# Will this change to a Trainium2 kernel pass its check?

The kernel runs 3 model parts in a row (nomic, lumina, bloom560) on the 8 cores of one Trainium2 chip. It is written with Tile and Bass and kept as a source tree under src/, which a build step joins into one file. The check builds it, runs it in the instruction-level simulator with the race detector on, and compares the outputs with a reference. The source before the change passes.

## The change

~~~diff
--- a/src/lumina/ffn.py
+++ b/src/lumina/ffn.py
@@ -56,7 +56,7 @@
         next(side, None)
     k.t[f"l_hid_free{q % 2}"] = done
     k.section.finish(k.pool, [k.at(f"l_part{q % 2}")], act.now)
-def rows(k, q):
+def rows(k, q, banks=(3, 3)):
     nc, pe, act, dve = k.nc, k.pe, k.act, k.dve
     t0, n = PARTS[q]
     parts, s = k.at(f"l_sum{q}"), k.at("l_s")[:, :, 0 : KB * n]
@@ -70,9 +70,9 @@
     ready = residual(k, q, slice(0, KB), s[:, 0, :], done)[1]
     for half in range(2):
         yield
-        done = turn(k, q, half, 3, ready)
+        done, bank = turn(k, q, half, banks[half], ready), banks[half]
         lane, copy = (act, nc.scalar.copy) if half else (dve, nc.vector.tensor_copy)
-        k.free[3] = lane.do([done], copy, k.at(f"l_rows{q}")[:, 768 * half : 768 * half + 768], k.bank(3, BF)[0:n, 0:768])
+        k.free[bank] = lane.do([done], copy, k.at(f"l_rows{q}")[:, 768 * half : 768 * half + 768], k.bank(bank, BF)[0:n, 0:768])
 def last_rows(k, q):
     nc, pe, act, dve = k.nc, k.pe, k.act, k.dve
     n = PARTS[q][1]
--- a/src/lumina/qkv.py
+++ b/src/lumina/qkv.py
@@ -4,6 +4,7 @@
 from src.common.warm import warm
 from src.lumina.config import EPS, HEADS, KT
 EARLY = 3
+LAG = 3
 def products(k, t, half):
     nc, pe, w = k.nc, k.pe, k.at("l_w")
     b0, z = (0, 2, 6)[t % 3], k.at(f"l_zs{'AB'[half]}")
@@ -38,7 +39,8 @@
     scale = act.do([done, k.t.get(f"l_rs_free{i}")], nc.scalar.activation, rs[:], ln[:], EXP, scale=-0.5)
     raw, a, b = (k.at(f"l_{name}{i}")[:].rearrange("p (h n) e -> p h n e", n=2) for name in ("raw", "ra", "rb"))
     cos, sin = (k.at("l_tabs")[:, n, :, t, :].unsqueeze(1).to_broadcast([128, 3, 2, 64]) for n in range(2))
-    done = rotate(k, raw, a, b, a, cos, sin, k.t[f"l_raw{t}"], k.t.get(f"l_rs_free{i}"))
+    dve.wait(k.t.get(f"l_rs_free{i}"))
+    done = rotate(k, raw, a, b, a, cos, sin, k.t[f"l_raw{t}"], None)
     k.t[f"l_raw_free{i}"] = done
     a, rot = k.at(f"l_ra{i}"), k.at(f"l_rot{i}")
     k.t[f"l_rot{t}"] = k.t[f"l_rs_free{i}"] = pool.do(
@@ -51,19 +53,19 @@
     k.pe.wait(k.t["l_w"], k.t["l_bias"], k.t["l_ones"])
     for t in range(EARLY):
         products(k, t, 0)
-    for t in range(KT + 2):
+    for t in range(KT + LAG):
         if t < KT:
             project_tile(k, t)
             if t == 0:
                 arrived()
-        if t == KT:
+        if t == KT + 1:
             warm(k, 6, 2)
-        if t == KT + 1:
+        if t == KT + 2:
             attention.start(0, 1)
             attention.start(1, 2)
             warm(k, 6, 3)
-        if t > 1:
-            transpose_heads(k, t - 2)
+        if t >= LAG:
+            transpose_heads(k, t - LAG)
         if t < KT:
             rotate_tile(k, t)
 
--- a/src/schedule.py
+++ b/src/schedule.py
@@ -113,11 +113,13 @@
     ffn_part(k, 3, bloom, after(6, l_ffn.rows(k, 2)))
     ex.send("sum3", l_ffn.part(k, 3))
     send_y1(k, ex, 2)
-    ffn_part(k, 4, bloom, drain=bloom, sent="b_part")
+    rows = after(3, l_ffn.rows(k, 3, (3, 4)))
+    ffn_part(k, 4, both(bloom, rows), drain=bloom, sent="b_part")
     ex.send("sum4", l_ffn.part(k, 4))
     ex.send("b_parts", k.at("b_part")[:])
     with section(k, "lumina_rows3", k.act):
-        l_ffn.last_rows(k, 3)
+        for _ in rows:
+            pass
     send_y1(k, ex, 3)
     with section(k, "lumina_rows4"):
         warm(k, 6, 4)
~~~

## Review

The diff raises the delay of transpose_heads in src/lumina/qkv.py from two tiles to three and moves the l_rs_free wait from an argument of rotate to a dve.wait ahead of the call. This look reads the whole of that file: which buffers carry l_rot from rotate_tile to transpose_heads, with what index, and what guards their reuse?

~~~text
$ cat -n src/lumina/qkv.py | sed -n '1,75p'
1	from src.common import heads
2	from src.common.names import ADD, EXP, LN, MUL, SQUARE, X
3	from src.common.rotary import rotate
4	from src.common.warm import warm
5	from src.lumina.config import EPS, HEADS, KT
6	EARLY = 3
7	def products(k, t, half):
8	    nc, pe, w = k.nc, k.pe, k.at("l_w")
9	    b0, z = (0, 2, 6)[t % 3], k.at(f"l_zs{'AB'[half]}")
10	    both = k.bank(b0, n=2)
11	    if half == 0:
12	        pe.wait(k.free[b0], k.free[b0 + 1])
13	    for n in range(2):
14	        cols, out = slice(288 * n, 288 * n + 288), both[:, 224 + 288 * n : 512 + 288 * n]
15	        if half == 0:
16	            nc.tensor.matmul(out, k.at("l_ones")[:], k.at("l_bias")[:, cols], start=True, stop=False)
17	        for i in range(3):
18	            inst = nc.tensor.matmul(out, z[:, t, i * 128 : i * 128 + 128], w[:, 3 * half + i, cols], start=False, stop=half == 1 and i == 2)
19	    return inst, b0, both
20	def project_tile(k, t):
21	    nc, pe, act = k.nc, k.pe, k.act
22	    if t >= EARLY:
23	        products(k, t, 0)
24	    inst, b0, both = products(k, t, 1)
25	    done = pe.tick(inst)
26	    i = t % 2
27	    kq = both[:, 224:608].rearrange("p (n h e) -> p n h e", n=2, e=64)
28	    mixed = lambda ap: ap.rearrange("p (h n) e -> p n h e", n=2)
29	    act.wait(done, k.t.get(f"l_ss_free{i}"), k.t.get(f"l_raw_free{i}"))
30	    k.t[f"l_sq{t}"] = act.tick(nc.scalar.activation(mixed(k.at(f"l_sqh{i}")[:]), kq, SQUARE))
31	    k.t[f"l_raw{t}"] = act.tick(nc.scalar.copy(mixed(k.at(f"l_raw{i}")[:]), kq))
32	    k.free[b0] = k.free[b0 + 1] = act.tick(nc.scalar.copy(k.at("v")[:, t, :, 0:64], both[:, 608:800].rearrange("p (h e) -> p h e", h=HEADS)))
33	def rotate_tile(k, t):
34	    nc, act, dve, pool, i = k.nc, k.act, k.dve, k.pool, t % 2
35	    ss, ln, rs = k.at(f"l_ss{i}"), k.at(f"l_lnh{i}"), k.at(f"l_rs{i}")
36	    k.t[f"l_ss_free{i}"] = summed = dve.do([k.t[f"l_sq{t}"]], nc.vector.tensor_reduce, ss[:], k.at(f"l_sqh{i}")[:], X, ADD)
37	    done = act.do([summed], nc.scalar.activation, ln[:], ss[:], LN, scale=1.0 / 64, bias=k.eps[EPS])
38	    scale = act.do([done, k.t.get(f"l_rs_free{i}")], nc.scalar.activation, rs[:], ln[:], EXP, scale=-0.5)
39	    raw, a, b = (k.at(f"l_{name}{i}")[:].rearrange("p (h n) e -> p h n e", n=2) for name in ("raw", "ra", "rb"))
40	    cos, sin = (k.at("l_tabs")[:, n, :, t, :].unsqueeze(1).to_broadcast([128, 3, 2, 64]) for n in range(2))
41	    done = rotate(k, raw, a, b, a, cos, sin, k.t[f"l_raw{t}"], k.t.get(f"l_rs_free{i}"))
42	    k.t[f"l_raw_free{i}"] = done
43	    a, rot = k.at(f"l_ra{i}"), k.at(f"l_rot{i}")
44	    k.t[f"l_rot{t}"] = k.t[f"l_rs_free{i}"] = pool.do(
45	        [done, scale, k.t.get(f"l_rot_free{i}"), pool.now], nc.gpsimd.tensor_tensor, rot[:], a[:], rs[:].unsqueeze(2).to_broadcast([128, 6, 64]), MUL)
46	def transpose_heads(k, t):
47	    i = t % 2
48	    k.t[f"l_rot_free{i}"], k.t["heads"][t] = heads.transpose(k, k.at(f"l_rot{i}"), True, t, 4 + i, k.t[f"l_rot{t}"])
49	def run(k, arrived, attention):
50	    k.t["heads"] = {}
51	    k.pe.wait(k.t["l_w"], k.t["l_bias"], k.t["l_ones"])
52	    for t in range(EARLY):
53	        products(k, t, 0)
54	    for t in range(KT + 2):
55	        if t < KT:
56	            project_tile(k, t)
57	            if t == 0:
58	                arrived()
59	        if t == KT:
60	            warm(k, 6, 2)
61	        if t == KT + 1:
62	            attention.start(0, 1)
63	            attention.start(1, 2)
64	            warm(k, 6, 3)
65	        if t > 1:
66	            transpose_heads(k, t - 2)
67	        if t < KT:
68	            rotate_tile(k, t)
~~~

The file shows l_rot, l_ra and l_rs indexed by t % 2, with transpose_heads setting l_rot_free and rotate_tile taking it on gpsimd; with LAG 3 rotate_tile of t likely precedes transpose_heads of t-2. From those lines: where are l_rot and its neighbours placed, and which lines across src/ name them?

~~~text
$ grep -rnE 'l_rot|l_raw|l_ra\b|"ra"|"rot|l_rs|l_rows|l_sum|l_ss|l_lnh|KT =|KT,' src
src/schedule.py:147:    y1, mine = k.outs[1][:, :].rearrange("(h r j) c -> h r j c", h=2, r=8), k.at(f"l_rows{q}")
src/common/plan.py:14:    over = pack(end(kept), ("l_sum0", received[0], BF), ("l_sum4", received[4], BF), ("l_rows0", (PARTS[0][1], 1536), BF))
src/common/plan.py:18:        *((f"l_rows{q}", (PARTS[q][1], 1536), BF) for q in (2, 3)),
src/common/plan.py:31:    sum1 = pack(end(low), ("l_sum1", received[1], BF))
src/common/plan.py:41:    rows = {f"l_rows{q}": Buffer({**over, **recv2}[n].at, [PARTS[q][1], 1536], BF) for q, n in ((1, "l_mixA"), (4, "l_rows0"))}
src/common/plan.py:42:    late = {f"l_sum{q}": Buffer(h[n].at, list(received[q]), BF) for q, n in ((2, "l_h2_1"), (3, "l_recvA"))}
src/common/plan.py:43:    assert late["l_sum3"].end <= h["l_h2_1"].at and late["l_sum2"].end <= h["l_h2_2"].at
src/common/exchange.py:12:     "b_part0": ("b_px", GATHER), **{f"sum{q}": (f"l_sum{q}", SCATTER) for q in range(2)}},
src/common/exchange.py:13:    {"b_mix": ("b_every", GATHER), "b_parts": ("b_parts", GATHER), **{f"sum{q}": (f"l_sum{q}", SCATTER) for q in range(2, 5)},
src/nomic/config.py:11:QT, KT = 5, 10
src/nomic/plan.py:4:from src.nomic.config import FB, KB, KT, OWN, QT
src/nomic/plan.py:8:        end(keep), ("n_cos", (128, KT, 32), BF), ("n_sin", (128, KT, 2, 32), BF), ("n_sinr", (128, KT, 32), BF), *((f"n_{n}{i}", (128, 6, 64), BF) for i in range(2) for n in ("raw", "rb", "rot")),
src/nomic/plan.py:11:    attn = pack(end(keep), ("n_mix", (128, QT, 192), BF), ("n_send", (96, 8, OWN), BF), ("n_pT0", (128, KT, 384), BF), ("n_pT1", (128, KT, 384), BF))
src/nomic/attend.py:7:    return Attention(k, "n", ITEMS, KT, [k.t["ones"], k.t["zeroed"]], mix, finish)
src/nomic/qkv.py:4:from src.nomic.config import HEADS, KB, KT, QT
src/nomic/qkv.py:40:    raw, b, rot = (k.at(f"n_{name}{i}")[:, 0 : 3 * n, :].rearrange("p (h n) e -> p h n e", n=n) for name in ("raw", "rb", "rot"))
src/lumina/config.py:16:QT = KT = 8
src/lumina/inputs.py:19:            own, other = (gain[:, j, :].unsqueeze(1).to_broadcast([128, KT, 32]) for j in (two, 1 - two))
src/lumina/plan.py:4:from src.lumina.config import D, KB, KT, MOST, OWN, PARTS
src/lumina/plan.py:13:    return pack(at, ("l_cos", (128, KT, 32), BF), ("l_sin", (128, KT, 32), BF), ("l_gain", (128, 2, 64), BF), ("l_tabs", (128, 2, 2, KT, 64), BF))
src/lumina/plan.py:18:            ("raw", (128, 6, 64), BF), ("ra", (128, 6, 64), BF), ("rb", (128, 6, 64), BF), ("rot", (128, 6, 64), BF),
src/lumina/plan.py:21:    attn = pack(at, ("l_pT0", (128, KT, 512), BF), ("l_pT1", (128, KT, 512), BF))
src/lumina/ffn.py:62:    parts, s = k.at(f"l_sum{q}"), k.at("l_s")[:, :, 0 : KB * n]
src/lumina/ffn.py:75:        k.free[3] = lane.do([done], copy, k.at(f"l_rows{q}")[:, 768 * half : 768 * half + 768], k.bank(3, BF)[0:n, 0:768])
src/lumina/ffn.py:79:    parts, w, sums, ready = k.at(f"l_sum{q}"), KB // 2 * n, [], []
src/lumina/ffn.py:92:        k.free[6 + half] = lane.do([done], copy, k.at(f"l_rows{q}")[:, 768 * half : 768 * half + 768], k.bank(6 + half, BF)[0:n, 0:768])
src/lumina/attend.py:8:    return Attention(k, "l", ITEMS, KT, [k.t["zeroed"]], mix, finish)
src/lumina/qkv.py:29:    act.wait(done, k.t.get(f"l_ss_free{i}"), k.t.get(f"l_raw_free{i}"))
src/lumina/qkv.py:31:    k.t[f"l_raw{t}"] = act.tick(nc.scalar.copy(mixed(k.at(f"l_raw{i}")[:]), kq))
src/lumina/qkv.py:35:    ss, ln, rs = k.at(f"l_ss{i}"), k.at(f"l_lnh{i}"), k.at(f"l_rs{i}")
src/lumina/qkv.py:36:    k.t[f"l_ss_free{i}"] = summed = dve.do([k.t[f"l_sq{t}"]], nc.vector.tensor_reduce, ss[:], k.at(f"l_sqh{i}")[:], X, ADD)
src/lumina/qkv.py:38:    scale = act.do([done, k.t.get(f"l_rs_free{i}")], nc.scalar.activation, rs[:], ln[:], EXP, scale=-0.5)
src/lumina/qkv.py:39:    raw, a, b = (k.at(f"l_{name}{i}")[:].rearrange("p (h n) e -> p h n e", n=2) for name in ("raw", "ra", "rb"))
src/lumina/qkv.py:41:    done = rotate(k, raw, a, b, a, cos, sin, k.t[f"l_raw{t}"], k.t.get(f"l_rs_free{i}"))
src/lumina/qkv.py:42:    k.t[f"l_raw_free{i}"] = done
src/lumina/qkv.py:43:    a, rot = k.at(f"l_ra{i}"), k.at(f"l_rot{i}")
src/lumina/qkv.py:44:    k.t[f"l_rot{t}"] = k.t[f"l_rs_free{i}"] = pool.do(
src/lumina/qkv.py:45:        [done, scale, k.t.get(f"l_rot_free{i}"), pool.now], nc.gpsimd.tensor_tensor, rot[:], a[:], rs[:].unsqueeze(2).to_broadcast([128, 6, 64]), MUL)
src/lumina/qkv.py:48:    k.t[f"l_rot_free{i}"], k.t["heads"][t] = heads.transpose(k, k.at(f"l_rot{i}"), True, t, 4 + i, k.t[f"l_rot{t}"])
~~~

The grep named src/lumina/plan.py line 18 as the place of rot. Hazards so far: rot overwritten by tile t before tile t-2 is transposed; the moved rotate wait; bank 4 in rows; attention starting beside the later transposes; the l_rows3 placement. How many rot buffers does the plan hold, and what lies in those bytes?

~~~text
$ cat -n src/lumina/plan.py | sed -n '1,50p'
1	from src.common.arena import pack
2	from src.common.names import BF, F32
3	from src.common.stream import matrix
4	from src.lumina.config import D, KB, KT, MOST, OWN, PARTS
5	def persist(at):
6	    return pack(
7	        at, ("l_cond", (128, 2, 12), F32), ("l_c12", (128, 12), BF), ("l_own", (128, 9), F32), ("l_mod", (128, 8, 9), F32), ("l_scale", (128, 2, 12), F32),
8	        ("l_shift", (128, 12), BF), ("l_xT", (128, 6, OWN), BF), ("l_ln", (128, OWN), F32), ("l_r", (128, OWN), F32),
9	    )
10	def folded(at):
11	    return pack(at, ("l_w", (128, 6, 576), BF), ("l_wt", (128, 576), F32), ("l_bias", (128, 576), BF), ("l_ones", (128, 128), BF))
12	def tables(at):
13	    return pack(at, ("l_cos", (128, KT, 32), BF), ("l_sin", (128, KT, 32), BF), ("l_gain", (128, 2, 64), BF), ("l_tabs", (128, 2, 2, KT, 64), BF))
14	def work(heads, at):
15	    front = pack(
16	        at, ("l_c6", (128, 6, OWN), F32), ("l_sq6", (128, 6, OWN), BF), ("l_zA", (128, 3, OWN), BF), ("l_zB", (128, 3, OWN), BF),
17	        *((f"l_{n}{i}", s, t) for i in range(2) for n, s, t in (
18	            ("raw", (128, 6, 64), BF), ("ra", (128, 6, 64), BF), ("rb", (128, 6, 64), BF), ("rot", (128, 6, 64), BF),
19	            ("sqh", (128, 6, 64), BF), ("ss", (128, 6), F32), ("lnh", (128, 6), F32), ("rs", (128, 6), F32))),
20	    )
21	    attn = pack(at, ("l_pT0", (128, KT, 512), BF), ("l_pT1", (128, KT, 512), BF))
22	    tail = pack(
23	        heads, ("l_res", (128, KB, OWN), F32), *((f"l_h{q}", (128, KB, n), BF) for q, (_, n) in enumerate(PARTS)), ("l_c", (128, KB, OWN), F32),
24	        *((f"l_{n}{i}", (128, 256), F32) for i in range(2) for n in ("tanh", "silu")), *((f"l_hid{i}", (128, 4, 256), BF) for i in range(2)),
25	    )
26	    over = {**pack(tail["l_tanh0"].at, ("l_mT", (128, KB, OWN), BF), ("l_sq", (128, KB, OWN), BF)), **pack(tail["l_h0"].at, ("l_xb", (128, KB, OWN), BF))}
27	    assert tail["l_hid1"].end <= attn["l_pT1"].end and tail["l_res"].end <= at
28	    last = pack(tail["l_c"].at, *((f"l_{n}{i}", (128, KB, MOST), t) for n, t in (("y", F32), ("yT", BF)) for i in range(2)))
29	    sums = pack(tail["l_hid1"].end, ("l_s", (128, 4, KB * MOST), F32))
30	    return {**front, **attn, **tail, **over, **last, **sums}
31	def sums(at):
32	    return pack(at, *((f"l_part{i}", (128, 8 * KB * MOST), BF) for i in range(2)))
33	def loads_mod(ins):
34	    w = ins["lumina_w_mod"]
35	    return [("l_wmod", (128, 4, 384), [(0, w[u * 512 : u * 512 + 512, c * 384 : c * 384 + 384])]) for c in range(3) for u in range(3)]
36	def loads(ins):
37	    qkv = []
38	    for u in range(4):
39	        rows = slice(u * 384, u * 384 + 384)
40	        qkv.append(("l_qkv", (128, 3, 576), [(192 * i, ins[f"lumina_w_{n}"][rows, :]) for i, n in enumerate("kqv")]))
41	    ffn = [unit for n in ("gate", "up", "down") for unit in matrix(f"l_{n}", ins[f"lumina_w_{n}"], 4, 512)]
42	    return qkv, loads_o(ins["lumina_w_o"]), ffn
43	def loads_o(w):
44	    out = []
45	    for c in range(0, D, 512):
46	        for u in range(2):
47	            out.append(("l_o", (128, 4, 512), [((0, 0), w[768 * u : 768 * u + 768, c : c + 512].rearrange("(k q) c -> q k c", q=192)[0:128])]))
48	        pairs = w[:, c : c + 512].rearrange("(m two q) c -> two q m c", two=2, q=192)
49	        out.append(("l_o", (128, 4, 512), [((64 * two, 0), pairs[two, 128:192]) for two in range(2)]))
50	    return out
~~~

src/lumina/plan.py lines 17 to 19 give two rot buffers, l_rot0 and l_rot1, and line 21 starts l_pT0 at the same address as the front group. So rot(t) and rot(t-2) share bytes. The qkv.py line 48 calls heads.transpose: how is it written, and what does it wait for and return?

~~~text
$ grep -rnE . src/common/heads.py
1:def fill(k):
2:    nc, dve, pool = k.nc, k.dve, k.pool
3:    dve.do([], nc.vector.memset, k.at("qT")[64:128, :, :], 0.0)
4:    zeroed = dve.do([], nc.vector.memset, k.at("kT")[64:128, :, :], 0.0)
5:    pool.do([zeroed, pool.now], nc.gpsimd.memset, k.at("kT")[64:65, :, :], 1.0)
6:    k.t["ones"] = pool.do([pool.now], nc.gpsimd.memset, k.at("v")[:, :, :, 64:65], 1.0)
7:    k.t["zeroed"] = zeroed
8:def clear_max(k):
9:    k.t["zeroed"] = k.pool.do([k.pe.now, k.pool.now], k.nc.gpsimd.memset, k.at("qT")[64:65, :, :], 0.0)
10:def transpose(k, rot, both, t, bank, ready):
11:    nc, pe, cols = k.nc, k.pe, slice(t * 128, t * 128 + 128)
12:    ps = k.bank(bank, rot.dtype)[:, 0:384].rearrange("p (h c) -> p h c", h=3)
13:    pe.wait(ready, k.free[bank])
14:    if both:
15:        for h in range(3):
16:            inst = nc.tensor.transpose(ps[:, h, :], rot[:, 2 * h : 2 * h + 2, :].rearrange("p n e -> p (n e)"), k.ident)
17:        copies = ((k.at("kT")[0:64, :, cols], ps[0:64]), (k.at("qT")[0:64, :, cols], ps[64:128]))
18:    else:
19:        nc.tensor.transpose(ps[:, 0, :], rot[:, 0:2, :].rearrange("p n e -> p (n e)"), k.ident)
20:        inst = nc.tensor.transpose(ps[0:64, 1, :], rot[:, 2, :], k.ident)
21:        copies = ((k.at("kT")[0:64, 0::2, cols], ps[0:64, 0:2]), (k.at("kT")[0:64, 1, cols], ps[64:128, 0]))
22:    done = pe.tick(inst)
23:    first = k.dve.do([done], nc.vector.tensor_copy, *copies[0])
24:    k.free[bank] = last = k.act.do([done, first], nc.scalar.copy, *copies[1])
25:    return done, (first, last)
~~~

The hunk of qkv.py line 41 passes None to rotate in place of a wait, and pool.do, act.tick and k.at carry the rest; the printed lines do not show their bodies. Where in src/ are rotate, do, wait, tick, now, at and turn defined?

~~~text
$ grep -rnE 'def (rotate|do|wait|tick|now|at|turn|after|both|ffn_part|residual|bank|warm)\b' src
src/schedule.py:81:def after(n, side):
src/schedule.py:89:def both(*sides):
src/schedule.py:129:def ffn_part(k, q, bloom, rows=iter(()), behind=None, drain=iter(()), sent=None):
src/common/warm.py:1:def warm(k, bank, n):
src/common/arena.py:26:    def at(self, name):
src/common/arena.py:31:    def bank(self, i, dtype=F32, n=1):
src/common/lanes.py:5:    def tick(self, inst):
src/common/lanes.py:9:    def wait(self, *tickets):
src/common/lanes.py:15:    def do(self, tickets, call, *args, **kw):
src/common/lanes.py:19:    def now(self):
src/common/lanes.py:24:    def tick(self, inst):
src/common/linear.py:7:    def at(self, b, col):
src/common/rotary.py:2:def rotate(k, x, a, b, out, cos, sin, ready, free):
src/lumina/ffn.py:93:def residual(k, q, blocks, total, done):
src/lumina/ffn.py:100:def turn(k, q, half, bank, ready):
src/lumina/oproj.py:10:def turn(k, received, first, bank, lane):
~~~

The greps show heads.transpose waiting on PE for its ready ticket and k.free[bank], and returning the PE ticket that becomes l_rot_free; wait, tick, do and now lie in src/common/lanes.py. What does a wait on a ticket lower to there, and does a None ticket or a missing one add no order?

~~~text
$ cat -n src/common/lanes.py | sed -n '1,60p'
1	class Lane:
2	    def __init__(self, tc, engine, name):
3	        self.engine, self.name = engine, name
4	        self.sem, self.count, self.seen = tc.alloc_semaphore(name), 0, {}
5	    def tick(self, inst):
6	        inst.then_inc(self.sem, 1)
7	        self.count += 1
8	        return self, self.count
9	    def wait(self, *tickets):
10	        for ticket in tickets:
11	            source, count = ticket or (self, 0)
12	            if self.seen.get(source.name, 0) < count:
13	                self.engine.wait_ge(source.sem, count)
14	                self.seen[source.name] = count
15	    def do(self, tickets, call, *args, **kw):
16	        self.wait(*tickets)
17	        return self.tick(call(*args, **kw))
18	    @property
19	    def now(self):
20	        return self, self.count
21	class Load:
22	    def __init__(self, tc, name):
23	        self.sem, self.name, self.count = tc.alloc_semaphore(name), name, 0
24	    def tick(self, inst):
25	        inst.then_inc(self.sem, 16)
26	        self.count += 16
27	        return self, self.count
~~~

src/common/lanes.py shows that a wait is a bare wait_ge on the ticket's count and that None adds no wait. By qkv.py line 45 tile 2 would then wait on no transpose of tile 0. Open also are the schedule hunks: what order do after, both and ffn_part give rows of part 3?

~~~text
$ cat -n src/schedule.py | sed -n '78,156p'
78	        warm(k, 4, 24)
79	def send_h(k, ex, q):
80	    ex.send(f"h2_{q}", k.at(f"l_h{q}")[:].rearrange("p b j -> p (b j)"))
81	def after(n, side):
82	    for _ in range(n):
83	        yield
84	    yield from side
85	def once(n, call):
86	    for _ in range(n):
87	        yield
88	    call()
89	def both(*sides):
90	    while [side for side in sides if next(side, side) is not side]:
91	        yield
92	def lumina_ffn_and_bloom(k, ex):
93	    with section(k, "lumina_ffn0", k.act):
94	        l_ffn.take(k)
95	        l_ffn.hidden(k, 0, once(1, lambda: k.stream.go(None, k.pe.now)))
96	        l_ffn.down(k, 0, iter(()))
97	        k.section.finish(k.pool, [k.at("b_part0")], k.dve.now)
98	    ex.send("b_part0", k.at("b_part0")[:].rearrange("p b t -> p (b t)"))
99	    ex.send("sum0", l_ffn.part(k, 0))
100	    send_h(k, ex, 2)
101	    bloom = after(5, b_attend.steps(k, lambda scored: k.stream.open(BEHIND_SCORES, scored)))
102	    ffn_part(k, 1, bloom, after(7, l_ffn.rows(k, 0)))
103	    ex.send("sum1", l_ffn.part(k, 1))
104	    send_h(k, ex, 3)
105	    send_h(k, ex, 4)
106	    ex.next_group()
107	    ffn_part(k, 2, bloom, after(6, l_ffn.rows(k, 1)), behind=lambda: k.stream.open(BEHIND_H2, k.pe.now), drain=bloom, sent="b_mix")
108	    ex.send("b_mix", k.at("b_mix")[:])
109	    ex.send("sum2", l_ffn.part(k, 2))
110	    send_y1(k, ex, 0)
111	    send_y1(k, ex, 1)
112	    bloom = after(5, b_ffn.steps(k))
113	    ffn_part(k, 3, bloom, after(6, l_ffn.rows(k, 2)))
114	    ex.send("sum3", l_ffn.part(k, 3))
115	    send_y1(k, ex, 2)
116	    ffn_part(k, 4, bloom, drain=bloom, sent="b_part")
117	    ex.send("sum4", l_ffn.part(k, 4))
118	    ex.send("b_parts", k.at("b_part")[:])
119	    with section(k, "lumina_rows3", k.act):
120	        l_ffn.last_rows(k, 3)
121	    send_y1(k, ex, 3)
122	    with section(k, "lumina_rows4"):
123	        warm(k, 6, 4)
124	        l_ffn.last_rows(k, 4)
125	    send_y1(k, ex, 4)
126	    with section(k, "bloom_final"):
127	        final.run(k)
128	    k.nc.scalar.dma_start(k.outs[2][:, :], k.at("b_y2")[:])
129	def ffn_part(k, q, bloom, rows=iter(()), behind=None, drain=iter(()), sent=None):
130	    with section(k, f"lumina_ffn{q}", k.act):
131	        side = both(bloom, rows)
132	        l_ffn.hidden(k, q, side)
133	        if behind:
134	            behind()
135	        l_ffn.down(k, q, side)
136	        for _ in both(rows, drain):
137	            pass
138	        if sent:
139	            k.section.finish(k.pool, [k.at(sent)], k.dve.now)
140	def pieces(q):
141	    t0, n = PARTS[q]
142	    for h in range(2):
143	        a, b = max(t0, 64 * h), min(t0 + n, 64 * h + 64)
144	        if a < b:
145	            yield h, a - 64 * h, slice(a - t0, b - t0)
146	def send_y1(k, ex, q):
147	    y1, mine = k.outs[1][:, :].rearrange("(h r j) c -> h r j c", h=2, r=8), k.at(f"l_rows{q}")
148	    others = ex.outs[f"y1_{q}"].rearrange("(r j) c -> r j c", r=8)[1:, :, 0:1536]
149	    place = lambda h, j, rows: y1[h, :, j : j + rows.stop - rows.start, :]
150	    for h, j, rows in pieces(q):
151	        k.nc.scalar.dma_start(place(h, j, rows)[0], mine[rows, :])
152	    ex.send_to_first(f"y1_{q}", mine[:], lambda: [k.nc.sync.dma_start(place(h, j, rows)[1:], others[:, rows, :]) for h, j, rows in pieces(q)])
153	def store_own_y0(k):
154	    out, y0 = k.outs[0], k.at("n_y0")
155	    for h in range(2):
156	        k.nc.scalar.dma_start(out[256 + 512 * h : 320 + 512 * h, :], y0[0:64, h, :])
~~~

By the diff of the schedule, rows of part 3 step beside bloom inside ffn_part 4, and any leftover steps run in the lumina_rows3 section; which banks bloom uses is not shown. This look reads src/lumina/ffn.py around the second hunk: what do hidden, down, rows, residual and turn wait for, and which banks and buffers do they share?

~~~text
$ cat -n src/lumina/ffn.py | sed -n '28,107p'
28	                t = act.do([done[0], k.t.get(f"l_tanh{i}")], nc.scalar.activation, tanh, ps, TANH, scale=0.5)
29	                s = k.free[bank] = k.t[f"l_tanh{i}"] = dve.do([t], nc.vector.scalar_tensor_tensor, silu, tanh, 1.0, ps, ADD, MUL)
30	            if f < FB - 1 and (w > 128 or bank == banks[1]):
31	                next(side, None)
32	        if (q, f) == (len(PARTS) - 1, FB - 1):
33	            for unit in k.t["l_ffn"]["gate"] + k.t["l_ffn"]["up"]:
34	                k.stream.release(unit, done[1])
35	        k.free[banks[1]] = k.t["l_hid"] = dve.do([s, done[1], act_free], nc.vector.scalar_tensor_tensor, hid[:, f, 0:w], silu, 0.5, ps, MUL, MUL)
36	    next(side, None)
37	def down(k, q, side):
38	    nc, pe, act = k.nc, k.pe, k.act
39	    n = PARTS[q][1]
40	    w, hid = 8 * n, k.at(f"l_hid{q % 2}")
41	    per, out = 512 // w, part(k, q).rearrange("p r (o j) -> p o r j", o=KB)
42	    pe.wait(k.t["l_hid"])
43	    for o in range(0, KB, per):
44	        left = (KB - o) // per - 1
45	        bank = 7 - left % 4
46	        pe.wait(k.free[bank])
47	        for i in range(per):
48	            for b in range(FB):
49	                inst = nc.tensor.matmul(k.bank(bank)[:, w * i : w * i + w], weights(k, "down", b, o + i), hid[:, b, 0:w], start=b == 0, stop=b == FB - 1)
50	        done = pe.tick(inst)
51	        src = k.bank(bank)[:, 0 : w * per].rearrange("p (o r j) -> p o r j", o=per, r=8)
52	        taken = first.part(k, o, per, src, done) if q == 0 and o < 8 else None
53	        k.free[bank] = act.do([done, taken], nc.scalar.copy, out[:, o : o + per], src)
54	        if left == 2:
55	            k.section.finish(act, [k.arena.psum[2]], act.now)
56	        next(side, None)
57	    k.t[f"l_hid_free{q % 2}"] = done
58	    k.section.finish(k.pool, [k.at(f"l_part{q % 2}")], act.now)
59	def rows(k, q):
60	    nc, pe, act, dve = k.nc, k.pe, k.act, k.dve
61	    t0, n = PARTS[q]
62	    parts, s = k.at(f"l_sum{q}"), k.at("l_s")[:, :, 0 : KB * n]
63	    for i in range(4):
64	        dve.do([], nc.vector.tensor_tensor, s[:, i, :], parts[:, i, :], parts[:, i + 4, :], ADD)
65	        if i % 2:
66	            yield
67	    for i, m in ((0, 2), (1, 3), (0, 1)):
68	        done = dve.do([dve.now], nc.vector.tensor_tensor, s[:, i, :], s[:, i, :], s[:, m, :], ADD)
69	    yield
70	    ready = residual(k, q, slice(0, KB), s[:, 0, :], done)[1]
71	    for half in range(2):
72	        yield
73	        done = turn(k, q, half, 3, ready)
74	        lane, copy = (act, nc.scalar.copy) if half else (dve, nc.vector.tensor_copy)
75	        k.free[3] = lane.do([done], copy, k.at(f"l_rows{q}")[:, 768 * half : 768 * half + 768], k.bank(3, BF)[0:n, 0:768])
76	def last_rows(k, q):
77	    nc, pe, act, dve = k.nc, k.pe, k.act, k.dve
78	    n = PARTS[q][1]
79	    parts, w, sums, ready = k.at(f"l_sum{q}"), KB // 2 * n, [], []
80	    for half in range(2):
81	        total = k.bank(4 + half)[:, 0:w]
82	        pe.wait(k.free[4 + half])
83	        for r in range(8):
84	            inst = nc.tensor.matmul(total, k.ident, parts[:, r, w * half : w * half + w], start=r == 0, stop=r == 7)
85	        sums.append((total, pe.tick(inst)))
86	    for half, (total, done) in enumerate(sums):
87	        k.free[4 + half], done = residual(k, q, slice(6 * half, 6 * half + 6), total, done)
88	        ready.append(done)
89	    for half in range(2):
90	        done = turn(k, q, half, 6 + half, ready[half])
91	        lane, copy = (dve, nc.vector.tensor_copy) if half else (act, nc.scalar.copy)
92	        k.free[6 + half] = lane.do([done], copy, k.at(f"l_rows{q}")[:, 768 * half : 768 * half + 768], k.bank(6 + half, BF)[0:n, 0:768])
93	def residual(k, q, blocks, total, done):
94	    dve, nc, (t0, n), nb = k.dve, k.nc, PARTS[q], blocks.stop - blocks.start
95	    y, yT = (k.at(f"l_{name}{q % 2}")[:, blocks, 0:n] for name in ("y", "yT"))
96	    gate = mod(k, 5)[:, blocks].unsqueeze(2).to_broadcast([128, nb, n])
97	    read = dve.do([done, k.t.get(f"l_y{q % 2}")], nc.vector.tensor_tensor, y, total.rearrange("p (b j) -> p b j", b=nb), gate, MUL)
98	    k.t[f"l_y{q % 2}"] = dve.do([read, k.t.get(f"l_yT{q % 2}")], nc.vector.tensor_tensor, yT, y, k.at("l_res")[:, blocks, t0 : t0 + n], ADD)
99	    return read, k.t[f"l_y{q % 2}"]
100	def turn(k, q, half, bank, ready):
101	    n = PARTS[q][1]
102	    yT, ps = k.at(f"l_yT{q % 2}")[:, :, 0:n], k.bank(bank, BF)[0:n, 0:768]
103	    k.pe.wait(ready, k.free[bank])
104	    for i in range(6):
105	        inst = k.nc.tensor.transpose(ps[:, 128 * i : 128 * i + 128], yT[:, 6 * half + i, :], k.ident)
106	    k.t[f"l_yT{q % 2}"] = done = k.pe.tick(inst)
107	    return done
~~~

src/lumina/ffn.py shows rows adding l_sum parts with no explicit ticket at line 64, turn waiting on k.free[bank] at line 103, and down taking banks 4 to 7 under k.free at lines 45 and 46. The grep placed at and bank in src/common/arena.py: do they hand out views of one memory without order of their own?

~~~text
$ cat -n src/common/arena.py | sed -n '1,70p'
1	from src.common.names import BF, F32
2	SLAB = 212_736
3	BYTES = {BF: 2, F32: 4}
4	class Buffer:
5	    def __init__(self, at, shape, dtype):
6	        self.at, self.shape, self.dtype = at, shape, dtype
7	        n = BYTES[dtype]
8	        for s in shape[1:]:
9	            n *= s
10	        self.end = at + (n + 31) // 32 * 32
11	def pack(at, *rows):
12	    out = {}
13	    for name, shape, dtype in rows:
14	        out[name] = Buffer(at, list(shape), dtype)
15	        at = out[name].end
16	    assert at <= SLAB, f"{name} ends at {at}"
17	    return out
18	def end(plan):
19	    return max(b.end for b in plan.values())
20	class Arena:
21	    def __init__(self, nc, base, plan):
22	        self.nc, self.base, self.plan = nc, base, plan
23	        self.tensors = {}
24	        self.psum = [nc.alloc_psum_tensor(f"banks{i}", [128, 1024], F32) for i in range(0, 8, 2)]
25	        self.bank_free = [None] * 8
26	    def at(self, name):
27	        if name not in self.tensors:
28	            b = self.plan[name]
29	            self.tensors[name] = self.nc.alloc_sbuf_tensor_at(name, b.shape, b.dtype, offset=self.base + b.at)
30	        return self.tensors[name]
31	    def bank(self, i, dtype=F32, n=1):
32	        ap = self.psum[i // 2][:, i % 2 * 512 : (i % 2 + n) * 512]
33	        return ap if dtype == F32 else ap.bitcast(dtype)
~~~

src/common/arena.py lines 26 to 33 hand out tensors at fixed offsets and views of PSUM pairs, and carry no order of their own; lines 18 to 28 do not show section.finish. ffn.py line 55 finishes psum[2], which holds banks 4 and 5; the second half of the rows of part 3 would turn in bank 4. In which file does a section wait and finish?

~~~text
$ grep -rnE 'def section|class Section|def finish|def begin|def start|tile_critical|\.section =|inputs\(|psum\[|after_kernel|wait_tile|def __(enter|exit)__' src
src/common/section.py:2:class Section:
src/common/section.py:13:    def finish(self, lane, tensors, *tickets):
src/common/section.py:17:def section(k, name, by=None):
src/common/section.py:19:    with k.tc.tile_critical(name=name, done=s.done):
src/common/arena.py:32:        ap = self.psum[i // 2][:, i % 2 * 512 : (i % 2 + n) * 512]
src/common/core.py:11:        self.marks, self.section = {}, None
src/common/attn.py:71:    def start(self, i, n):
src/common/attn.py:100:    def begin_scores(self, i):
src/lumina/ffn.py:55:            k.section.finish(act, [k.arena.psum[2]], act.now)
~~~

The grep showed finish at line 13 and section at line 17 of src/common/section.py, with a tile_critical block at line 19. For the rows hazard: how does finish at ffn.py line 55 tie psum[2] to an early ticket, and does a section order instructions inside itself?

~~~text
$ cat -n src/common/section.py | sed -n '1,40p'
1	from contextlib import contextmanager
2	class Section:
3	    def __init__(self, k):
4	        self.k, self.done, self.listed, self.counts = k, {}, set(), {}
5	    def mark(self, lane, tensors):
6	        if lane.name not in self.k.marks:
7	            self.k.marks[lane.name] = self.k.tc.alloc_semaphore(f"mark_{lane.name}")
8	        sem = self.k.marks[lane.name]
9	        self.counts[sem] = self.counts.get(sem, 0) + 1
10	        lane.engine.nop().then_inc(sem, 1)
11	        self.done[sem, self.counts[sem]] = [t[:] for t in tensors]
12	        self.listed |= {t.name for t in tensors}
13	    def finish(self, lane, tensors, *tickets):
14	        lane.wait(*tickets)
15	        self.mark(lane, tensors)
16	@contextmanager
17	def section(k, name, by=None):
18	    k.section, lane = s, by = Section(k), by or k.pool
19	    with k.tc.tile_critical(name=name, done=s.done):
20	        yield
21	        lane.wait(k.pe.now, k.act.now, k.dve.now, k.pool.now)
22	        aps = (getattr(x, "bass_ap", None) for inst in k.nc.cur_bb.bb.instructions for x in (*inst.ins, *inst.outs))
23	        used = {ap.tensor.name for ap in aps if ap is not None} - s.listed
24	        s.mark(lane, [t for t in (*k.arena.tensors.values(), *k.arena.psum) if t.name in used])
~~~

src/common/section.py hands its marks to a tile_critical block as done=; inside the block it adds the ticket waits and nops of finish and of the block's end, and qkv.py calls no finish, so the order of the rot overwrite has to come from tickets. In src/common/rotary.py from line 2: on which engine does rotate write a, does the dve.wait before it replace the free ticket, and does rotate tie the pool product to PE? Bloom's banks stay open.

~~~text
$ cat -n src/common/rotary.py | sed -n '1,30p'
1	from src.common.names import ADD, MUL
2	def rotate(k, x, a, b, out, cos, sin, ready, free):
3	    nc, dve = k.nc, k.dve
4	    halves = lambda ap: [ap[:, :, :, 0:32], ap[:, :, :, 32:64]]
5	    dve.wait(ready)
6	    if cos.shape[3] == 64:
7	        dve.tick(nc.vector.tensor_tensor(a, x, cos, MUL))
8	    else:
9	        wide = lambda ap: ap.rearrange("p h n (two i) -> p (h n) two i", two=2)
10	        dve.tick(nc.vector.tensor_tensor(wide(a), wide(x), cos, MUL))
11	    for to, other, s in zip(halves(b), reversed(halves(x)), halves(sin)):
12	        done = dve.tick(nc.vector.tensor_tensor(to, other, s, MUL))
13	    dve.wait(done, free)
14	    flat = lambda ap: ap.rearrange("p h n e -> p (h n e)")
15	    return dve.tick(nc.vector.tensor_tensor(flat(out), flat(a), flat(b), ADD))
~~~

src/common/rotary.py showed that rotate writes a and out on dve alone, so the earlier dve.wait stands ahead of the free wait it replaces, and nothing there ties the product of tile t to PE's transpose of tile t-2. In iteration 2 pool writes l_rot0 for tile 2 with l_rot_free0 unset, and iteration 3 emits the transpose of tile 0. Bloom's use of bank 4 and the arrival of l_sum3 stay open. Does the check report this overwrite?

## Verdict

1. The change delays transpose_heads from t-2 to t-3, moves a wait ahead of rotate, and steps rows of part 3 beside bloom with banks 3 and 4.
2. Buffers: plan.py 17-18 and qkv.py 43, 47 give two, l_rot0 and l_rot1, so tiles t and t-2 share bytes.
3. Before: iteration t emitted transpose_heads(t-2) ahead of rotate_tile(t) (qkv.py 65-68). Its PE ticket was in l_rot_free (line 48) for the pool product (line 45).
4. Now: iteration 2 emits rotate_tile(2) with l_rot_free0 unset; the transpose of tile 0 comes in iteration 3. Tile 3 likewise finds l_rot_free1 unset; from tile 4 on the ticket is that of the transpose of t-4, not of t-2.
5. Other order: lanes.py 9-13 adds only ticket waits, arena.py 26-33 none, section.py inside a block only the waits of finish and of the block's end, none of them in qkv.py. PE waits for l_rot0 and k.free[4] (heads.py 13), neither of which covers the product of tile 2. No cycle: that product waits on less than before.
6. Rotate wait: rotary.py 5-15 runs on dve, behind the moved wait. The rotate wait is closed.
7. Bank 4: turn waits on k.free[4] and rows sets it (ffn.py 103, 75); down does likewise (46, 53). Bloom's banks and the arrival of l_sum3 were not read, so they stay open.
8. Weightiest: step 4, pool writing l_rot while PE may still read it, with nothing ordering the two.

Forecast: data race.

## The check

~~~text
tile_stack_nomic_lumina_bloom560.py: 45 modules, 1802 lines
E   concourse.bass_interp.WorkerRaceCondition: Worker process crashed during simulation: 2 (exit code 1), 3 (exit code 1), 4 (exit code 1), 5 (exit code 1), 6 (exit code 1), 7 (exit code 1), 8 (exit code 1)
E   Worker 2 raised bass_rust.RaceCondition: Single-core race (core 1)
E   WRITE(timed_kernel/l_rot0_2833) without proper synchronization with prior op READ(timed_kernel/l_rot0_2833) which is PE instruction #1356, but this WRITE is only synchronized with PE instructions through #1341.
E   Prior Instruction I-2919 :  PE Matmult wait:S[pool]>=20 out=[dt.bfloat16@banks4_set:[[2048, 128], [1, 128]]] in=[dt.bfloat16@timed_kernel/ident_136_set:[[128, 128], [1, 128]], dt.bfloat16@timed_kernel/l_rot0_2833_set:[[384, 128], [1, 128]]] start_tensor_calc=True stop_tensor_calc=True is_transpose=True tile_size=(128, 128) tile_position=(0, 0)  layer=timed_kernel
E   Current Instruction I-2898 :  PL TensorTensor wait:S[pool]>=21 out=[dt.bfloat16@timed_kernel/l_rot0_2833_set:[[384, 128], [1, 384]]] in=[dt.bfloat16@timed_kernel/l_ra0_2825_set:[[384, 128], [1, 384]], dt.float32@timed_kernel/l_rs0_2818_set:[[6, 128], [1, 6], [0, 64]]] op=AluOpType.mult  update:S[pool]++1 layer=timed_kernel
E   Prior READ AP: PhysicalAccessPattern(ap=[[384, 128], [1, 128]], offset=0, dtype=dt.bfloat16, dynamic_ap_info=None, memref='timed_kernel/l_rot0_2833', memsetref='timed_kernel/l_rot0_2833_set', shape_register=None, bass_ap=None)
E   Current WRITE AP: PhysicalAccessPattern(ap=[[384, 128], [1, 384]], offset=0, dtype=dt.bfloat16, dynamic_ap_info=None, memref='timed_kernel/l_rot0_2833', memsetref='timed_kernel/l_rot0_2833_set', shape_register=None, bass_ap=None)
E   Shadow view of prior READ:1879
E   Shadow view of current WRITE:1858
E   Prior Instruction Traceback:
E     File "test_sim_stack_nomic_lumina_bloom560.py", line 1161, in test_tile_stack_nomic_lumina_bloom560
E       _rtest()
E     File "test_sim_stack_nomic_lumina_bloom560.py", line 867, in test_tile_stack_nomic_lumina_bloom560
E       _ret = tile_stack_nomic_lumina_bloom560_kernel(tc, ins, outs)
E     File "src/main.py:8, in tile_stack_nomic_lumina_bloom560_kernel
E       schedule__run(tc, ins, outs)
E     File "src/schedule.py:177, in schedule__run
E       schedule__lumina(k, ex)
E     File "src/schedule.py:57, in schedule__lumina
E       lumina_qkv__run(k, lambda: k.stream.go("b_qk", k.pe.now), attention)
E     File "src/lumina/qkv.py:68, in lumina_qkv__run
E       lumina_qkv__transpose_heads(k, t - lumina_qkv__LAG)
E     File "src/lumina/qkv.py:50, in lumina_qkv__transpose_heads
E       k.t[f"l_rot_free{i}"], k.t["heads"][t] = common_heads__transpose(k, k.at(f"l_rot{i}"), True, t, 4 + i, k.t[f"l_rot{t}"])
E     File "src/common/heads.py:16, in common_heads__transpose
E       inst = nc.tensor.transpose(ps[:, h, :], rot[:, 2 * h : 2 * h + 2, :].rearrange("p n e -> p (n e)"), k.ident)
E   Current Instruction Traceback:
E     File "test_sim_stack_nomic_lumina_bloom560.py", line 1161, in test_tile_stack_nomic_lumina_bloom560
E       _rtest()
E     File "test_sim_stack_nomic_lumina_bloom560.py", line 867, in test_tile_stack_nomic_lumina_bloom560
E       _ret = tile_stack_nomic_lumina_bloom560_kernel(tc, ins, outs)
E     File "src/main.py:8, in tile_stack_nomic_lumina_bloom560_kernel
E       schedule__run(tc, ins, outs)
E     File "src/schedule.py:177, in schedule__run
E       schedule__lumina(k, ex)
E     File "src/schedule.py:57, in schedule__lumina
E       lumina_qkv__run(k, lambda: k.stream.go("b_qk", k.pe.now), attention)
E     File "src/lumina/qkv.py:70, in lumina_qkv__run
E       lumina_qkv__rotate_tile(k, t)
E     File "src/lumina/qkv.py:46, in lumina_qkv__rotate_tile
...
E     File "src/common/lanes.py:17, in do
E       return self.tick(call(*args, **kw))
E   caused by RuntimeError: in instruction I-2898: OpDebugInfo(OpDebugInfoData { op_name: None, tensorizer_id: None, filename: Some("tile_stack_nomic_lumina_bloom560.py"), lineno: Some(61), bass_funcname: Some("common_lanes__Lane.do"), kernel_name: Some("test_tile_stack_nomic_lumina_bloom560:timed_kernel"), 
E   (The other workers' errors are in this exception's `raised`, and on stderr.)
1 failed
~~~

## Finding the cause

The check names l_rot0 and the PE transpose of heads.py line 16, read against the pool product, so the overwrite in step 4 of the verdict is what fired. A third rot buffer would hold LAG 3. The listing of src/lumina/plan.py printed the work plan; which lines in src/ call work and read the end of the front group?

~~~text
$ grep -rnE 'l_plan|lumina\.plan|\.work\(|\bwork\(|^OWN|OWN =|OWN,? ?.*=|l_rs1|l_rot1|end\(' src
src/bloom/plan.py:7:def work(at):
src/schedule.py:34:    ex.send("n_mix", k.at("n_send")[:])
src/schedule.py:37:    ex.send("mod", k.at("l_own")[:])
src/schedule.py:46:    ex.send("zA", k.at("l_zA")[:].rearrange("p b c -> p (b c)"))
src/schedule.py:50:    ex.send("zB", k.at("l_zB")[:].rearrange("p b c -> p (b c)"))
src/schedule.py:65:    ex.send("mixA", k.at("l_mixA")[:])
src/schedule.py:66:    ex.send("mixB", k.at("l_mixB")[:])
src/schedule.py:74:    ex.send("x16", k.at("b_x16")[:].rearrange("p b t -> p (b t)"))
src/schedule.py:80:    ex.send(f"h2_{q}", k.at(f"l_h{q}")[:].rearrange("p b j -> p (b j)"))
src/schedule.py:98:    ex.send("b_part0", k.at("b_part0")[:].rearrange("p b t -> p (b t)"))
src/schedule.py:99:    ex.send("sum0", l_ffn.part(k, 0))
src/schedule.py:103:    ex.send("sum1", l_ffn.part(k, 1))
src/schedule.py:108:    ex.send("b_mix", k.at("b_mix")[:])
src/schedule.py:109:    ex.send("sum2", l_ffn.part(k, 2))
src/schedule.py:114:    ex.send("sum3", l_ffn.part(k, 3))
src/schedule.py:118:    ex.send("sum4", l_ffn.part(k, 4))
src/schedule.py:119:    ex.send("b_parts", k.at("b_part")[:])
src/common/arena.py:18:def end(plan):
src/common/stream.py:32:            self.free.append((i, ticket))
src/common/stream.py:77:            self.free.append((slot, ticket))
src/common/swiglu.py:30:            done.append(k.pe.tick(inst) if inst is not None else k.pe.now)
src/common/plan.py:11:    kept = lumina.persist(end(const))
src/common/plan.py:12:    folded = lumina.folded(end(kept))
src/common/plan.py:14:    over = pack(end(kept), ("l_sum0", received[0], BF), ("l_sum4", received[4], BF), ("l_rows0", (PARTS[0][1], 1536), BF))
src/common/plan.py:15:    recv1 = pack(end(folded), ("l_zsA", (128, 8, 384), BF), ("l_zsB", (128, 8, 384), BF), ("n_recv", (96, 8, 160), BF))
src/common/plan.py:17:        end(folded), *((n, (128, 8, 128), BF) for n in ("b_x16s", "b_px", "b_parts")), ("b_every", (128, 8, 16), BF), ("l_mixA", (128, 8, 128), BF), ("l_mixB", (128, 8, 64), BF),
src/common/plan.py:21:        max(end(recv1), end(recv2)), ("qT", (128, 3, 1024), BF), ("kT", (128, 3, 1280), BF), ("v", (128, 10, 3, 65), BF),
src/common/plan.py:26:    first = nomic.work(end(heads))
src/common/plan.py:27:    tabs = lumina.tables(end(first))
src/common/plan.py:28:    second = lumina.work(heads["qT"].at, end(heads))
src/common/plan.py:30:    third = bloom.work(low["b_vv"].end)
src/common/plan.py:31:    sum1 = pack(end(low), ("l_sum1", received[1], BF))
src/common/plan.py:38:    assert late_slots["ring28"].end == ring[f"ring{ONCE.stop - 1}"].end and end(second) <= low["b_vv"].end and end(third) <= ring["ring0"].at
src/common/plan.py:44:    assert end(over) <= end(folded) and end(tabs) <= ring["ring0"].at and end(h) <= SLAB
src/common/plan.py:45:    assert end(sum1) <= ring[f"ring{KEPT.start}"].at, f"{end(sum1)} past slot {KEPT.start} at {ring[f'ring{KEPT.start}'].at}"
src/common/exchange.py:25:    def send(self, name, src):
src/nomic/config.py:13:OWN = 160
src/nomic/plan.py:5:def work(at):
src/nomic/plan.py:8:        end(keep), ("n_cos", (128, KT, 32), BF), ("n_sin", (128, KT, 2, 32), BF), ("n_sinr", (128, KT, 32), BF), *((f"n_{n}{i}", (128, 6, 64), BF) for i in range(2) for n in ("raw", "rb", "rot")),
src/nomic/plan.py:11:    attn = pack(end(keep), ("n_mix", (128, QT, 192), BF), ("n_send", (96, 8, OWN), BF), ("n_pT0", (128, KT, 384), BF), ("n_pT1", (128, KT, 384), BF))
(58 lines in all)
~~~

The grep printed line 28 of src/common/plan.py, which places the front and attention groups of lumina's work plan at end(heads); line 27 places tables at the end of the nomic group. This look reads the whole layout: which tensors lie just past the front group while the tiles rotate, and may 768 bytes more be put there?

~~~text
$ cat -n src/common/plan.py | sed -n '1,60p'
1	from src.bloom import plan as bloom
2	from src.common.arena import SLAB, Buffer, end, pack
3	from src.common.names import BF, F32
4	from src.lumina import plan as lumina
5	from src.lumina.config import KB, PARTS
6	from src.nomic import plan as nomic
7	SLOTS, KEPT, ONCE, TURNED = 28, range(10, 21), range(4), range(4, 8)
8	BEHIND_OPROJ, BEHIND_SCORES, BEHIND_H2 = range(28, 29), range(29, 33), range(33, 34)
9	def whole():
10	    const = pack(0, ("ident", (128, 128), BF), ("ones", (128, 128), BF), ("rows", (128, 128), BF), ("table", (128, 128), F32), ("eps", (128, 3), F32))
11	    kept = lumina.persist(end(const))
12	    folded = lumina.folded(end(kept))
13	    received = {q: (128, 8, KB * n) for q, (_, n) in enumerate(PARTS)}
14	    over = pack(end(kept), ("l_sum0", received[0], BF), ("l_sum4", received[4], BF), ("l_rows0", (PARTS[0][1], 1536), BF))
15	    recv1 = pack(end(folded), ("l_zsA", (128, 8, 384), BF), ("l_zsB", (128, 8, 384), BF), ("n_recv", (96, 8, 160), BF))
16	    recv2 = pack(
17	        end(folded), *((n, (128, 8, 128), BF) for n in ("b_x16s", "b_px", "b_parts")), ("b_every", (128, 8, 16), BF), ("l_mixA", (128, 8, 128), BF), ("l_mixB", (128, 8, 64), BF),
18	        *((f"l_rows{q}", (PARTS[q][1], 1536), BF) for q in (2, 3)),
19	    )
20	    heads = pack(
21	        max(end(recv1), end(recv2)), ("qT", (128, 3, 1024), BF), ("kT", (128, 3, 1280), BF), ("v", (128, 10, 3, 65), BF),
22	        *((f"{n}{i}", s, t) for i in range(2) for n, s, t in (("part", (128, 4, 3), F32), ("negm", (128, 4), BF), ("recip", (128, 4), F32))),
23	    )
24	    ring = pack(SLAB - SLOTS * 4096, *((f"ring{i}", (128, 2048), BF) for i in range(SLOTS)))
25	    down = lumina.sums(ring["ring0"].at)
26	    first = nomic.work(end(heads))
27	    tabs = lumina.tables(end(first))
28	    second = lumina.work(heads["qT"].at, end(heads))
29	    low = bloom.persist(second["l_pT1"].end, ring[f"ring{TURNED.start}"].at)
30	    third = bloom.work(low["b_vv"].end)
31	    sum1 = pack(end(low), ("l_sum1", received[1], BF))
32	    h = pack(ring[f"ring{KEPT.stop}"].at, ("l_recvA", (128, 8, 128), BF), ("l_recvB", (128, 8, 64), BF), *((f"l_h2_{q}", shape, BF) for q, shape in received.items()))
33	    late_slots = {
34	        f"ring{i}": Buffer(at + 4096 * j, [128, 2048], BF)
35	        for at, slots in ((down["l_part1"].end, BEHIND_OPROJ), (low["b_kT"].at, BEHIND_SCORES), (h["l_h2_2"].at, BEHIND_H2))
36	        for j, i in enumerate(slots)
37	    }
38	    assert late_slots["ring28"].end == ring[f"ring{ONCE.stop - 1}"].end and end(second) <= low["b_vv"].end and end(third) <= ring["ring0"].at
39	    assert low["b_kT"].end == ring[f"ring{TURNED.stop - 1}"].end == late_slots["ring32"].end
40	    n_w = {"n_w": Buffer(folded["l_w"].at, [128, 3, 6, 192], BF)}
41	    rows = {f"l_rows{q}": Buffer({**over, **recv2}[n].at, [PARTS[q][1], 1536], BF) for q, n in ((1, "l_mixA"), (4, "l_rows0"))}
42	    late = {f"l_sum{q}": Buffer(h[n].at, list(received[q]), BF) for q, n in ((2, "l_h2_1"), (3, "l_recvA"))}
43	    assert late["l_sum3"].end <= h["l_h2_1"].at and late["l_sum2"].end <= h["l_h2_2"].at
44	    assert end(over) <= end(folded) and end(tabs) <= ring["ring0"].at and end(h) <= SLAB
45	    assert end(sum1) <= ring[f"ring{KEPT.start}"].at, f"{end(sum1)} past slot {KEPT.start} at {ring[f'ring{KEPT.start}'].at}"
46	    parts = [const, kept, folded, over, recv1, recv2, heads, first, tabs, second, down, low, third, sum1, ring, h, late, late_slots, n_w, rows]
47	    out = {name: b for part in parts for name, b in part.items()}
48	    assert sum(map(len, parts)) == len(out), "two buffers of one name"
49	    return out
50	def loads(ins):
51	    n_o, n_ffn = nomic.loads(ins)
52	    l_qkv, l_o, l_ffn = lumina.loads(ins)
53	    return lumina.loads_mod(ins) + n_o + n_ffn[:18] + l_qkv + n_ffn[18:] + bloom.loads_keys(ins), l_o + l_ffn + bloom.loads(ins), "b_k"
~~~

src/common/plan.py places nomic's group and lumina's front group at end(heads), and tables at end(first), so a longer front that stops below tables leaves them alone. Tables were printed in src/lumina/plan.py; the nomic sizes were not fully shown. How long is nomic's work group, which sets the address of l_tabs?

~~~text
$ cat -n src/nomic/plan.py | sed -n '1,30p'
1	from src.common.arena import end, pack
2	from src.common.names import BF, F32
3	from src.common.stream import matrix
4	from src.nomic.config import FB, KB, KT, OWN, QT
5	def work(at):
6	    keep = pack(at, ("n_own", (80, 2, 768), BF), ("n_ownT", (128, KB, OWN), BF))
7	    front = pack(
8	        end(keep), ("n_cos", (128, KT, 32), BF), ("n_sin", (128, KT, 2, 32), BF), ("n_sinr", (128, KT, 32), BF), *((f"n_{n}{i}", (128, 6, 64), BF) for i in range(2) for n in ("raw", "rb", "rot")),
9	        ("n_xT", (128, KB, KT * 128), BF), ("n_x0", (128, 5, 768), BF), ("n_x1", (128, 5, 768), BF),
10	    )
11	    attn = pack(end(keep), ("n_mix", (128, QT, 192), BF), ("n_send", (96, 8, OWN), BF), ("n_pT0", (128, KT, 384), BF), ("n_pT1", (128, KT, 384), BF))
12	    tail = pack(
13	        attn["n_pT0"].at, ("n_res", (128, KB, OWN), F32), ("n_ln", (128, OWN), F32), ("n_r", (128, OWN), F32), ("n_y0T", (128, KB, OWN), BF),
14	        ("n_c", (128, KB, OWN), F32), ("n_sq", (128, KB, OWN), BF), ("n_xb", (128, KB, OWN), BF),
15	        ("n_hid", (128, FB, OWN), BF), *((f"n_{n}{i}", (128, 3, OWN), F32) for i in range(2) for n in ("tanh", "silu")),
16	        ("n_y0", (80, 2, 768), BF),
17	    )
18	    return {**keep, **front, **attn, **tail}
19	def loads(ins):
20	    ffn = []
21	    for c in range(3):
22	        for n in ("gate", "up"):
23	            ffn += matrix(f"n_{n}", ins[f"nomic_w_{n}"][:, c * 1024 : c * 1024 + 1024], 2, 1024)
24	    return matrix("n_o", ins["nomic_w_o"], 8, 256, 96), ffn + matrix("n_down", ins["nomic_w_down"], 8, 256)
~~~

The layout at src/lumina/plan.py lines 15 to 21 lays l_pT0 and l_pT1 over the front group, and qkv.py starts attention beside the last transposes. In src/common/attn.py from the grep's line 71: does start write pT, and what does a write of pT wait for with regard to the front buffers?

~~~text
$ cat -n src/common/attn.py | sed -n '20,99p'
20	        for j, (c, w) in enumerate(chunks):
21	            for t in range(t0, t1):
22	                bank = self.s_turn % 3
23	                self.s_turn += 1
24	                pe.wait(self.free[bank], *self.ready, *(ticket for tile in (t, *range(c // 128, (c + w) // 128)) for ticket in self.k.t["heads"][tile]))
25	                done = pe.tick(self.nc.tensor.matmul(self.bank(bank)[:, 0:w], self.b["qT"][:, h, t * 128 : t * 128 + 128], self.b["kT"][:, h, c : c + w], start=True, stop=True))
26	                dve.wait(done)
27	                self.free[bank] = dve.tick(self.nc.vector.tensor_reduce(part[:, t - t0, j : j + 1], self.bank(bank)[:, 0:w], X, MAX))
28	                yield
29	        dve.wait(dve.now, self.negm_free.get(i % 2))
30	        self.maxed[i] = dve.tick(self.nc.vector.tensor_reduce(negm[:, 0 : t1 - t0], part[:, 0 : t1 - t0, 0 : len(chunks)], X, MAX, negate=True))
31	    def max_rows(self, i):
32	        h, t0, t1 = self.items[i]
33	        pe, act = self.l.pe, self.l.act
34	        bank = 3 + self.t_turn % 3
35	        self.t_turn += 1
36	        pe.wait(self.free[bank], self.maxed[i])
37	        for t in range(t0, t1):
38	            done = pe.tick(self.nc.tensor.matmul(self.bank(bank)[64:65, (t - t0) * 128 : (t - t0) * 128 + 128], self.b["negm"][i % 2][:, t - t0 : t - t0 + 1], self.k.ident, start=True, stop=True))
39	        self.negm_free[i % 2] = done
40	        act.wait(done)
41	        self.free[bank] = self.rows = act.tick(self.nc.scalar.copy(self.b["qT"][64:65, h, t0 * 128 : t1 * 128], self.bank(bank)[64:65, 0 : (t1 - t0) * 128]))
42	    def exp_step(self, i, b):
43	        h, t0, t1 = self.items[i]
44	        pe, act = self.l.pe, self.l.act
45	        w = (t1 - t0) * 128
46	        bank = 3 + self.t_turn % 3
47	        self.t_turn += 1
48	        pe.wait(self.free[bank])
49	        done = pe.tick(self.nc.tensor.matmul(self.bank(bank)[:, 0:w], self.b["kT"][:, h, b * 128 : b * 128 + 128], self.b["qT"][:, h, t0 * 128 : t1 * 128], start=True, stop=True))
50	        act.wait(done, self.pt_free.get(i % 2) if b == 0 else None)
51	        self.exped[i] = self.free[bank] = act.tick(self.nc.scalar.activation(self.b["pT"][i % 2][:, b, 0:w], self.bank(bank)[:, 0:w], EXP, scale=0.125))
52	    def value_steps(self, i):
53	        h, t0, t1 = self.items[i]
54	        pe, dve, n = self.l.pe, self.l.dve, t1 - t0
55	        bank = 6 + i % 2
56	        out = self.bank(bank)[:, 0 : n * 65].rearrange("p (t e) -> p t e", t=n)
57	        pe.wait(self.free[bank], self.exped[i])
58	        for t in range(n):
59	            for b in range(self.kt):
60	                inst = self.nc.tensor.matmul(out[:, t, :], self.b["pT"][i % 2][:, b, t * 128 : t * 128 + 128], self.b["v"][:, b, h, :], start=b == 0, stop=b == self.kt - 1)
61	            if t == n - 1:
62	                self.pt_free[i % 2] = done = pe.tick(inst)
63	            yield
64	        recip = self.b["recip"][i % 2]
65	        dve.wait(done)
66	        got = dve.tick(self.nc.vector.reciprocal(recip[:, 0:n], out[:, :, 64]))
67	        dve.wait(got)
68	        mixed = self.free[bank] = dve.tick(self.nc.vector.tensor_tensor(self.mix(h, t0, t1), out[:, :, 0:64], recip[:, 0:n].unsqueeze(2).to_broadcast([128, n, 64]), MUL))
69	        yield
70	        self.finish(self.items[i], mixed)
71	    def start(self, i, n):
72	        for _ in range(n):
73	            next(self.scores[i])
74	    def run(self):
75	        n, pe = len(self.items), self.l.pe
76	        for _ in self.scores[0]:
77	            warm(self.k, 5, 1)
78	        scores = self.begin_scores(1)
79	        self.max_rows(0)
80	        for i in range(n):
81	            values = self.value_steps(i - 1) if i else iter(())
82	            pe.wait(self.rows)
83	            for b in range(self.kt):
84	                if b == self.kt - 1 and i + 1 < n:
85	                    for _ in scores:
86	                        pass
87	                    scores = self.begin_scores(i + 2)
88	                    self.max_rows(i + 1)
89	                self.exp_step(i, b)
90	                if b < self.kt - 1:
91	                    next(scores, None)
92	                if b % 2:
93	                    next(values, None)
94	                if i == n - 1 and b % 2 == 0:
95	                    warm(self.k, 2, 1)
96	            for _ in values:
97	                pass
98	        for _ in self.value_steps(n - 1):
99	            pass
~~~

The nomic plan starts its tail at n_pT0, so a third rot of 768 bytes at the end of the front group would meet nomic's tail tensors, and attention writes pT only in run, behind PE products that wait on heads. How does src/schedule.py order nomic's last sections against lumina's qkv, and which lines of lumina surround it?

~~~text
$ cat -n src/schedule.py | sed -n '18,78p'
18	from src.lumina.config import PARTS
19	from src.nomic import attend, ffn, inputs, oproj, output, qkv
20	def nomic(k, ex):
21	    with section(k, "nomic_attention"):
22	        inputs.load_weights(k)
23	        inputs.load(k)
24	        consts.fill(k)
25	        consts.load(k)
26	        heads.fill(k)
27	        fold.fill(k)
28	        k.stream.feed()
29	        l_inputs.load(k)
30	        warm(k, 7, 10)
31	        attention = attend.attention(k)
32	        qkv.run(k, lambda: mod.silu(k, 6), lambda: (consts.table(k, 4), attention.start(0, 2)))
33	        attention.run()
34	    ex.send("n_mix", k.at("n_send")[:])
35	    with section(k, "modulation"):
36	        mod.product(k, 5)
37	    ex.send("mod", k.at("l_own")[:])
38	    with section(k, "nomic_tail", k.dve):
39	        k.nc.scalar.preload_act_table_set(k.EXP_LN)
40	        heads.clear_max(k)
41	        l_inputs.tables(k)
42	        warm(k, 7, 4)
43	        oproj.run(k)
44	        ffn.run(k)
45	        z.run(k)
46	    ex.send("zA", k.at("l_zA")[:].rearrange("p b c -> p (b c)"))
47	    with section(k, "nomic_rows"):
48	        fold.split_bias(k)
49	        output.run(k)
50	    ex.send("zB", k.at("l_zB")[:].rearrange("p b c -> p (b c)"))
51	    with section(k, "bloom_keys"):
52	        cache.keys(k, 0)
53	    store_own_y0(k)
54	def lumina(k, ex):
55	    with section(k, "lumina_attention", k.dve):
56	        attention = l_attend.attention(k)
57	        l_qkv.run(k, lambda: k.stream.go("b_qk", k.pe.now), attention)
58	        k.section.finish(k.pool, [k.at(n) for n in ("l_zsA", "l_zsB", "l_w")], k.pe.now)
59	        setup.load(k)
60	        setup.constants(k)
61	        cache.load_values(k)
62	        attention.run()
63	    ex.send_to_first("y0", k.at("n_y0")[:].rearrange("p h c -> p (h c)"), lambda: store_y0(k, ex))
64	    ex.next_group()
65	    ex.send("mixA", k.at("l_mixA")[:])
66	    ex.send("mixB", k.at("l_mixB")[:])
67	    with section(k, "lumina_oproj"):
68	        l_oproj.run(k)
69	    for q in range(len(PARTS)):
70	        with section(k, f"lumina_h{q}"):
71	            l_oproj.part(k, q)
72	        if q < 2:
73	            send_h(k, ex, q)
74	    ex.send("x16", k.at("b_x16")[:].rearrange("p b t -> p (b t)"))
75	    with section(k, "lumina_wait"):
76	        k.nc.scalar.preload_act_table_set(k.EXP_TANH)
77	        k.stream.open(BEHIND_OPROJ, k.pe.now)
78	        warm(k, 4, 24)
~~~

The schedule emits nomic's sections before lumina_attention, and tile 2's rot waits on PE through l_raw2, so the bytes past l_rs1 likely stay ordered. Rows of part 3 now have bank 4 for their second half, and the verdict left bloom's banks open: which bloom lines take PSUM banks, and with which waits?

~~~text
$ grep -rnE 'bank|psum|yield' src/bloom
src/bloom/first.py:8:    total = k.bank(0)[:, 0:128]
src/bloom/norm.py:11:    yield
src/bloom/norm.py:16:    yield
src/bloom/norm.py:17:    yield
src/bloom/norm.py:18:    yield
src/bloom/final.py:5:    total, ps = k.at("b_total"), k.bank(0)[:, 0:128]
src/bloom/final.py:11:    ps = k.bank(0, BF)[0:16, 0:1024]
src/bloom/setup.py:12:def run(k, bank):
src/bloom/setup.py:16:    ps = k.bank(bank)[0:32, 0:1]
src/bloom/setup.py:17:    done = pe.do([picked, k.t["b_small"], k.free[bank]], nc.tensor.matmul, ps, sel[:], k.at("b_slope")[:], start=True, stop=True)
src/bloom/setup.py:18:    k.free[bank] = done = dve.do([done], nc.vector.tensor_scalar, neg[:], ps, -1.0, None, MUL)
src/bloom/ffn.py:5:def product(k, name, units, bank, rhs, nk, nb, ready):
src/bloom/ffn.py:6:    ps = k.bank(bank)[:, 0 : nb * 16].rearrange("p (b t) -> p b t", b=nb)
src/bloom/ffn.py:7:    k.pe.wait(k.free[bank], *ready)
src/bloom/ffn.py:15:                yield
src/bloom/ffn.py:19:            yield
src/bloom/ffn.py:23:    yield from product(k, "b_o", 4, 0, lambda i: k.at("b_every")[:, i, :], 8, KB, [])
src/bloom/ffn.py:24:    yield
src/bloom/ffn.py:29:    yield
src/bloom/ffn.py:30:    yield from norm(k, x1, k.at("b_xb"), cast, "g_m", "b_m")
src/bloom/ffn.py:33:    yield from product(k, "b_up", 2, 1, lambda i: k.at("b_hT")[:, i, :], 8, 4, [k.t["b_hT"]])
src/bloom/ffn.py:34:    yield
src/bloom/ffn.py:41:    yield
src/bloom/ffn.py:43:    yield
src/bloom/ffn.py:46:    yield
src/bloom/ffn.py:48:    yield from product(k, "b_down", 2, 0, lambda i: k.at("b_hid")[:, i, :], 4, KB, [k.t["b_hid"]])
src/bloom/ffn.py:52:    yield from oproj(k)
src/bloom/ffn.py:53:    yield from hidden(k)
src/bloom/ffn.py:54:    yield from down(k)
src/bloom/cache.py:7:def keys(k, bank):
src/bloom/cache.py:12:        at = bank + b % 4
src/bloom/cache.py:13:        ps = k.bank(at).rearrange("p (j c) -> p j c", j=4)
src/bloom/attend.py:8:    acc = k.bank(0)[:, 0:32].rearrange("p (n t) -> p n t", n=2)
src/bloom/attend.py:20:    yield
src/bloom/attend.py:21:    acc = k.bank(1)[0:32, 0:128]
src/bloom/attend.py:27:    yield
src/bloom/attend.py:31:    s, sn = k.bank(2)[0:32, :], k.bank(0)[0:32, 0:1]
src/bloom/attend.py:38:            yield
src/bloom/attend.py:41:    yield
src/bloom/attend.py:45:    yield
(52 lines in all)
~~~

Bloom's ffn lines show banks 0 and 1 with k.free waits, so bank 4 is not shown as bloom's. In hidden of src/lumina/ffn.py a step may run between a product and line 35, which frees banks[1]. Which banks does hidden take, and could a row turn in bank 3 or 4 fall inside an open product?

~~~text
$ cat -n src/lumina/ffn.py | sed -n '1,36p'
1	from src.bloom import first
2	from src.common.names import ADD, BF, MUL, TANH
3	from src.lumina.config import FB, KB, PARTS
4	from src.lumina.mod import mod
5	def take(k):
6	    k.t["l_ffn"] = {name: [k.stream.take(f"l_{name}") for _ in range(3)] for name in ("gate", "up", "down")}
7	def weights(k, name, b, f):
8	    units = k.t["l_ffn"][name]
9	    return units[f // 4][:, b, f % 4 * 128 : f % 4 * 128 + 128] if name == "down" else units[b // 4][:, b % 4, f * 128 : f * 128 + 128]
10	def part(k, q):
11	    size = 8 * KB * PARTS[q][1]
12	    return k.at(f"l_part{q % 2}")[:, 0:size].rearrange("p (r c) -> p r c", r=8)
13	def hidden(k, q, side):
14	    nc, pe, act, dve = k.nc, k.pe, k.act, k.dve
15	    x, hid = k.at(f"l_h2_{q}")[:].rearrange("p r (b j) -> p b r j", b=KB), k.at(f"l_hid{q % 2}")
16	    act_free, w = k.t.get(f"l_hid_free{q % 2}"), 8 * PARTS[q][1]
17	    for f in range(FB):
18	        i = f % 2
19	        banks, done = (4 + i, 6 + i), []
20	        tanh, silu = k.at(f"l_tanh{i}")[:, 0:w], k.at(f"l_silu{i}")[:, 0:w]
21	        for bank, name in zip(banks, ("gate", "up")):
22	            ps = k.bank(bank)[:, 0:w]
23	            pe.wait(k.free[bank])
24	            for b in range(KB):
25	                inst = nc.tensor.matmul(ps, weights(k, name, b, f), x[:, b], start=b == 0, stop=b == KB - 1)
26	            done.append(pe.tick(inst))
27	            if bank == banks[0]:
28	                t = act.do([done[0], k.t.get(f"l_tanh{i}")], nc.scalar.activation, tanh, ps, TANH, scale=0.5)
29	                s = k.free[bank] = k.t[f"l_tanh{i}"] = dve.do([t], nc.vector.scalar_tensor_tensor, silu, tanh, 1.0, ps, ADD, MUL)
30	            if f < FB - 1 and (w > 128 or bank == banks[1]):
31	                next(side, None)
32	        if (q, f) == (len(PARTS) - 1, FB - 1):
33	            for unit in k.t["l_ffn"]["gate"] + k.t["l_ffn"]["up"]:
34	                k.stream.release(unit, done[1])
35	        k.free[banks[1]] = k.t["l_hid"] = dve.do([s, done[1], act_free], nc.vector.scalar_tensor_tensor, hid[:, f, 0:w], silu, 0.5, ps, MUL, MUL)
36	    next(side, None)
~~~

hidden takes banks 4 to 7 and frees the gate bank at line 29, ahead of the step at line 31, so a turn in bank 4 waits on it. The patch still needs the width OWN of zA and zB, since l_rot2 is to end inside l_pT1. What values does src/lumina/config.py give, PARTS included?

~~~text
$ cat -n src/lumina/config.py | sed -n '1,40p'
1	ALL8 = ("core_a", "core_b", "hbm")
2	SHARDS = {
3	    "lumina_w_mod": (None, ALL8),
4	    "lumina_b_mod": (ALL8,),
5	    "lumina_w_q": (None, ALL8),
6	    "lumina_w_k": (None, ALL8),
7	    "lumina_w_v": (None, ALL8),
8	    "lumina_w_gate": (None, ALL8),
9	    "lumina_w_up": (None, ALL8),
10	    "lumina_w_down": (ALL8,),
11	}
12	T, D, FF = 1024, 1536, 4096
13	KB = D // 128
14	FB = 4
15	HEADS = 3
16	QT = KT = 8
17	ITEMS = ((0, 0, 1), (0, 1, 4), (0, 4, 8), (1, 0, 4), (1, 4, 8), (2, 0, 4), (2, 4, 6), (2, 6, 8))
18	OWN = 128
19	PARTS = ((0, 16), (16, 32), (48, 32), (80, 32), (112, 16))
20	MOST = max(n for _, n in PARTS)
21	EPS = 1e-6
~~~

src/lumina/config.py gives OWN 128 and PARTS of 16 for part 4. The front group ends at 6144 + 2 × 3936 = 14016 bytes past its start, and 768 more make 14784, inside the 16384 of l_pT0 and l_pT1. Nomic's tail there is likely dead or ordered through PE by the raw tickets. Does a third rot buffer, indexed by t % 3, remove the race?

The race detector names the pool TensorTensor writing l_rot0 (I-2898, rotate_tile) and the PE transpose reading l_rot0 (I-2919, transpose_heads through heads.py line 16). The WRITE is synchronized with PE only through instruction 1341, while the READ is 1356. src/lumina/plan.py holds two rot buffers, and rotate_tile and transpose_heads index them by t % 2. With LAG = 3, the loop emits rotate_tile(t) before transpose_heads(t - 2), so l_rot_free still holds the ticket of the transpose of t - 4, or nothing for tiles 2 and 3. Nothing then keeps the pool from overwriting tile t - 2. The LAG = 3 line and the transpose_heads(k, t - LAG) line set this off: in this order of calls a lag of three keeps the rot of three tiles in use at once, and there were two buffers.

~~~diff
--- a/src/lumina/plan.py
+++ b/src/lumina/plan.py
@@ -17,6 +17,7 @@
         *((f"l_{n}{i}", s, t) for i in range(2) for n, s, t in (
             ("raw", (128, 6, 64), BF), ("ra", (128, 6, 64), BF), ("rb", (128, 6, 64), BF), ("rot", (128, 6, 64), BF),
             ("sqh", (128, 6, 64), BF), ("ss", (128, 6), F32), ("lnh", (128, 6), F32), ("rs", (128, 6), F32))),
+        ("l_rot2", (128, 6, 64), BF),
     )
     attn = pack(at, ("l_pT0", (128, KT, 512), BF), ("l_pT1", (128, KT, 512), BF))
     tail = pack(
--- a/src/lumina/qkv.py
+++ b/src/lumina/qkv.py
@@ -42,12 +42,12 @@
     dve.wait(k.t.get(f"l_rs_free{i}"))
     done = rotate(k, raw, a, b, a, cos, sin, k.t[f"l_raw{t}"], None)
     k.t[f"l_raw_free{i}"] = done
-    a, rot = k.at(f"l_ra{i}"), k.at(f"l_rot{i}")
+    a, rot = k.at(f"l_ra{i}"), k.at(f"l_rot{t % LAG}")
     k.t[f"l_rot{t}"] = k.t[f"l_rs_free{i}"] = pool.do(
-        [done, scale, k.t.get(f"l_rot_free{i}"), pool.now], nc.gpsimd.tensor_tensor, rot[:], a[:], rs[:].unsqueeze(2).to_broadcast([128, 6, 64]), MUL)
+        [done, scale, k.t.get(f"l_rot_free{t % LAG}"), pool.now], nc.gpsimd.tensor_tensor, rot[:], a[:], rs[:].unsqueeze(2).to_broadcast([128, 6, 64]), MUL)
 def transpose_heads(k, t):
-    i = t % 2
-    k.t[f"l_rot_free{i}"], k.t["heads"][t] = heads.transpose(k, k.at(f"l_rot{i}"), True, t, 4 + i, k.t[f"l_rot{t}"])
+    i = t % LAG
+    k.t[f"l_rot_free{i}"], k.t["heads"][t] = heads.transpose(k, k.at(f"l_rot{i}"), True, t, 4 + t % 2, k.t[f"l_rot{t}"])
 def run(k, arrived, attention):
     k.t["heads"] = {}
     k.pe.wait(k.t["l_w"], k.t["l_bias"], k.t["l_ones"])
~~~

The race on l_rot0 likely goes away, since iteration t transposes tile t - 3 before rotating tile t into the same buffer and the pool waits on that ticket. The kernel likely passes; the part 3 rows in ffn_part 4 remain the less certain place, because the arrival of l_sum3 was not read.

~~~text
tile_stack_nomic_lumina_bloom560.py: 45 modules, 1803 lines
Relative error of output 0 in the simulator: 3.199e-03
Relative error of output 1 in the simulator: 3.838e-03
Relative error of output 2 in the simulator: 6.006e-03
1 passed
~~~

The fix was run again with one part left out at a time (lines of the changed kernel):
- src/lumina/plan.py:20: needed; without it: E   KeyError: 'l_rot2'
- src/lumina/qkv.py:45: needed; without it: E   concourse.bass_interp.WorkerRaceCondition: Worker process crashed during simulation: 1 (exit code 1), 2 (exit code 1), 3 (exit code 1), 4 (exit code 1), 5 (exit code 1), 6 (exit code 1), 7 (exit c
- src/lumina/qkv.py:47: not needed, the check passes without it.
- src/lumina/qkv.py:49: needed; without it: E   concourse.bass_interp.WorkerRaceCondition: Worker process crashed during simulation: 1 (exit code 1), 2 (exit code 1), 3 (exit code 1), 4 (exit code 1), 5 (exit code 1), 6 (exit code 1), 7 (exit c

What is left of the fix, which passes:

~~~diff
--- a/src/lumina/plan.py
+++ b/src/lumina/plan.py
@@ -17,6 +17,7 @@
         *((f"l_{n}{i}", s, t) for i in range(2) for n, s, t in (
             ("raw", (128, 6, 64), BF), ("ra", (128, 6, 64), BF), ("rb", (128, 6, 64), BF), ("rot", (128, 6, 64), BF),
             ("sqh", (128, 6, 64), BF), ("ss", (128, 6), F32), ("lnh", (128, 6), F32), ("rs", (128, 6), F32))),
+        ("l_rot2", (128, 6, 64), BF),
     )
     attn = pack(at, ("l_pT0", (128, KT, 512), BF), ("l_pT1", (128, KT, 512), BF))
     tail = pack(
--- a/src/lumina/qkv.py
+++ b/src/lumina/qkv.py
@@ -42,12 +42,12 @@
     dve.wait(k.t.get(f"l_rs_free{i}"))
     done = rotate(k, raw, a, b, a, cos, sin, k.t[f"l_raw{t}"], None)
     k.t[f"l_raw_free{i}"] = done
-    a, rot = k.at(f"l_ra{i}"), k.at(f"l_rot{i}")
+    a, rot = k.at(f"l_ra{i}"), k.at(f"l_rot{t % LAG}")
     k.t[f"l_rot{t}"] = k.t[f"l_rs_free{i}"] = pool.do(
         [done, scale, k.t.get(f"l_rot_free{i}"), pool.now], nc.gpsimd.tensor_tensor, rot[:], a[:], rs[:].unsqueeze(2).to_broadcast([128, 6, 64]), MUL)
 def transpose_heads(k, t):
-    i = t % 2
-    k.t[f"l_rot_free{i}"], k.t["heads"][t] = heads.transpose(k, k.at(f"l_rot{i}"), True, t, 4 + i, k.t[f"l_rot{t}"])
+    i = t % LAG
+    k.t[f"l_rot_free{i}"], k.t["heads"][t] = heads.transpose(k, k.at(f"l_rot{i}"), True, t, 4 + t % 2, k.t[f"l_rot{t}"])
 def run(k, arrived, attention):
     k.t["heads"] = {}
     k.pe.wait(k.t["l_w"], k.t["l_bias"], k.t["l_ones"])
~~~

## Why

With LAG = 3 in src/lumina/qkv.py, rotate_tile(t) was emitted before transpose_heads(t - 2), though both used the same one of two buffers. For tile 2, l_rot_free0 was still unset, and the check raised RaceCondition: the pool's write of l_rot0 was synchronized with PE only through #1341, while PE's read was #1356. With l_rot2 added and the buffer chosen by t % LAG, the check passed, also with the product's l_rot_free lookup left at t % 2. By the code, heads.py lines 23 and 24 have dve and act wait for the transpose of t - 3, and the pool waits for later work of both; no run isolates these paths. Before the change and in the version that passed, a buffer's previous tile was transposed ahead of the rotate_tile that refilled it; in the change that raced, after.

Read before the verdict: src/lumina/qkv.py:1-75, src/lumina/plan.py:1-50, src/common/lanes.py:1-60, src/schedule.py:78-156, src/lumina/ffn.py:28-107, src/common/arena.py:1-70, src/common/section.py:1-40, src/common/rotary.py:1-30.
